# Will this change to a Trainium2 kernel pass its check?

The kernel runs 3 model parts in a row (ditxl, bertb, codegen350) on the 8 cores of one Trainium2 chip. It is written with Tile and Bass and kept as a source tree under src/, which a build step joins into one file. The check builds it, runs it in the instruction-level simulator with the race detector on, and compares the outputs with a reference. The source before the change passes.

## The change

~~~diff
--- a/src/bertb/config.py
+++ b/src/bertb/config.py
@@ -9,5 +9,5 @@
 B_V, B_O, G_A, B_A, B_DOWN, G_M, B_M, B_Q, B_K = 0, 6, 12, 18, 24, 30, 36, 42, 44
 C_GA, C_BA, C_UP, C_DOWN, ROWS = 46, 54, 62, 66, 74
 BROWS, WQKV, WO = 18, 20, 23
-WUP, WDN = (26, 28, 29, 30), (31, 32, 33, 35)
+WUP, WDN = (24, 25, 26, 27), (28, 30, 31, 32)
 
--- a/src/bertb/heads.py
+++ b/src/bertb/heads.py
@@ -2,10 +2,11 @@
 from src.bertb import config as c
 from src.bertb import qkv
 from src.ditxl.config import NT as N
-BASE = dict(pe=4 * N + 2, max=2 * N, row=2, exp=2 * N, pv=2, mix=4)
+BASE = dict(pe=4 * N + 4, max=2 * N, row=4, exp=2 * N, pv=2, mix=4)
+O_BANKS = (6, 7)
 def run(k):
     t, s, pe = k.t, k.s, k.pe
-    a = attn.Heads(c.NT, c.E, c.AUG, c.SCALE, qkv.BANKS, (6, 7), (t.b_qT0, t.b_qT1), (t.b_kT0, t.b_kT1), t.b_vA, t.b_pT, t.b_nmax, t.b_rec, t.b_mix, BASE)
+    a = attn.Heads(c.NT, c.E, c.AUG, c.SCALE, qkv.BANKS, O_BANKS, (t.b_qT0, t.b_qT1), (t.b_kT0, t.b_kT1), t.b_vA, t.b_pT, t.b_nmax, t.b_rec, t.b_mix, BASE)
     pe.wait_ge(s.bq_act, 2)
     pe.wait_ge(s.bq_dve, 2)
     for i in range(c.NT):
@@ -14,5 +15,6 @@
             pe.wait_ge(s.bq_act, 4)
         attn.s_tile(k, a, 0, i), attn.maximum(k, a, 0, i)
     pe.wait_ge(s.up_act, 10)
+    attn.row(k, a, 0, 0)
     attn.second_half(k, a)
 
--- a/src/codegen350/config.py
+++ b/src/codegen350/config.py
@@ -5,5 +5,5 @@
 EPS = 1e-5
 PIECE = 24
 GROUP = 8
-KEYS = (27, 34, 24, 25)
+KEYS = (34, 35, 29, 33)
 
--- a/src/common/attn.py
+++ b/src/common/attn.py
@@ -15,7 +15,7 @@
     elif h == 1 and i == 0:
         pe.wait_ge(s.at_max, b["max"] + n - 1)
     elif h == 1 and i == 1:
-        pe.wait_ge(s.at_row, b["row"] + 1)
+        pe.wait_ge(s.at_row, b["row"] + 1 + (n > 4))
     elif h == 1:
         pe.wait_ge(s.at_exp, b["exp"] + i - 1)
     r = i if h == 0 else n + 1 + 2 * i
@@ -26,28 +26,42 @@
 def maximum(k, a, h, i):
     s, dve, n = k.s, k.dve, a.n
     r = i if h == 0 else n + 1 + 2 * i
-    dve.wait_ge(s.at_pe, a.b["pe"] + r + 1)
+    dve.wait_ge(s.at_pe, a.b["pe"] + seen(a, r))
     dve.reduce_max(a.nmax[:, h * n + i : h * n + i + 1], slot(k, a, r)[:, : 128 * n], axis=AX.X, negate=True).then_inc(s.at_max, 1)
-def row(k, a, h):
+def parts(a):
+    return (0, 4, a.n) if a.n > 4 else (0, 0, a.n)
+def row(k, a, h, p):
     s, pe, n, b = k.s, k.pe, a.n, a.b
     r = n if h == 0 else 3 * n + 1
-    pe.wait_ge(s.at_max, b["max"] + n * (h + 1))
-    if h == 1:
+    first, last = parts(a)[p : p + 2]
+    if p == 0 and h == 0:
+        pe.wait_ge(s.at_max, b["max"] + n - 2)
+    elif p == 0:
         pe.wait_ge(s.at_exp, b["exp"] + n - 1)
+    if first == last:
+        return
+    pe.wait_ge(s.at_max, b["max"] + n * h + last)
     ps = slot(k, a, r)
-    for i in range(n):
-        last = pe.matmul(ps[a.aug : a.aug + 1, 128 * i : 128 * i + 128], a.nmax[:, h * n + i : h * n + i + 1], k.t.ident[:], start=True, stop=True)
-    last.then_inc(s.at_pe, 1)
-def empty_row(k, a, h, engine):
+    for i in range(first, last):
+        mm = pe.matmul(ps[a.aug : a.aug + 1, 128 * i : 128 * i + 128], a.nmax[:, h * n + i : h * n + i + 1], k.t.ident[:], start=True, stop=True)
+    mm.then_inc(s.at_pe, 1)
+def empty_row(k, a, h, p, engine):
     n = a.n
     r = n if h == 0 else 3 * n + 1
-    engine.wait_ge(k.s.at_pe, a.b["pe"] + r + 1)
-    out, ps = a.qT[h][a.aug : a.aug + 1, :], slot(k, a, r)[a.aug : a.aug + 1, : 128 * n]
-    (engine.copy(out, ps) if engine is k.act else engine.tensor_copy(out, ps)).then_inc(k.s.at_row, 1)
+    first, last = (128 * x for x in parts(a)[p : p + 2])
+    if first == last:
+        return
+    engine.wait_ge(k.s.at_pe, a.b["pe"] + seen(a, r) - 1 + (p == 1))
+    out, ps = a.qT[h][a.aug : a.aug + 1, first:last], slot(k, a, r)[a.aug : a.aug + 1, first:last]
+    done = engine.copy(out, ps) if engine is k.act else engine.tensor_copy(out, ps)
+    done.then_inc(k.s.at_row, 1)
+def seen(a, r):
+    more = a.n > 4
+    return r + 1 + more * ((r >= a.n) + (r >= 3 * a.n + 1))
 def t_tile(k, a, h, i):
     s, pe, n, b = k.s, k.pe, a.n, a.b
     if i == 0:
-        pe.wait_ge(s.at_row, b["row"] + h + 1)
+        pe.wait_ge(s.at_row, b["row"] + (h + 1) * (1 + (n > 4)))
     if h == 0:
         pe.wait_ge(s.at_max, b["max"] + n + i)
     elif i == 1:
@@ -62,7 +76,7 @@
 def exp(k, a, h, i):
     s, act, n = k.s, k.act, a.n
     r = n + 2 + 2 * i if h == 0 else 3 * n + 2 + i
-    act.wait_ge(s.at_pe, a.b["pe"] + r + 1)
+    act.wait_ge(s.at_pe, a.b["pe"] + seen(a, r))
     act.activation(a.pT[:, h, i, :], slot(k, a, r)[:, : 128 * n], ACT.Exp, scale=a.scale).then_inc(s.at_exp, 1)
 def pv(k, a, h, i):
     s, pe, n = k.s, k.pe, a.n
@@ -84,8 +98,8 @@
     dve.tensor_mul(a.mix[:, :, a.e * h : a.e * h + a.e], o[:, :, : a.e], a.rec[:].to_broadcast([128, n, a.e])).then_inc(s.at_mix, 1)
 def second_half(k, a):
     n = a.n
-    row(k, a, 0)
-    empty_row(k, a, 0, k.act)
+    row(k, a, 0, 1)
+    empty_row(k, a, 0, 1, k.act)
     for i in range(n):
         s_tile(k, a, 1, i)
         maximum(k, a, 1, i)
@@ -93,15 +107,18 @@
         exp(k, a, 0, i)
         if i:
             pv(k, a, 0, i - 1)
-    row(k, a, 1)
-    empty_row(k, a, 1, k.dve)
+    row(k, a, 1, 0)
+    empty_row(k, a, 1, 0, k.dve)
     pv(k, a, 0, n - 1)
-    finish(k, a, 0)
+    row(k, a, 1, 1)
+    empty_row(k, a, 1, 1, k.dve)
     for i in range(n):
         t_tile(k, a, 1, i)
         exp(k, a, 1, i)
         if i:
             pv(k, a, 1, i - 1)
+        else:
+            finish(k, a, 0)
     pv(k, a, 1, n - 1)
     finish(k, a, 1)
 
--- a/src/common/sems.py
+++ b/src/common/sems.py
@@ -1,6 +1,6 @@
 from src.common.stream import NAMES as STREAM
 DITXL = (
-    "w_q w_v b1_pe b1_dve rows_m rows_1 rows_d co_pe co_dve md_pe md_act md_dve md_h md_ha x_m1 x_m2 sd_pe sd_dve sd_act x_st ln_nm ln_ev ln_evd ln_tp qk_pe qk_act qk_dve qv_pe qv_act qt_pe qt_act qt_dve own_pe own_dve "
+    "w_q w_v b1_pe b1_dve rows_m rows_1 rows_d co_pe co_dve md_pe md_act md_dve md_h md_ha x_m1 x_m2 sd_st sd_ag sd_act ln_nm ln_ev ln_evd ln_tp qk_pe qk_act qk_dve qv_pe qv_act qt_pe qt_act qt_dve own_pe own_dve "
     "x_mix0 x_mix1 op_pe op_dve op_act x_h2_00 x_h2_01 x_h2_02 x_h2_10 x_h2_11 x_h2_12 up_pe up_act dn_pe dn_dve "
     "x_ff_00 x_ff_01 x_ff_02 x_ff_10 x_ff_11 x_ff_12 rd_pe rd_dve "
     "ro_pe ro_act x_y0_0 x_y0_1"
@@ -11,5 +11,5 @@
 CODEGEN350 = (
     "rows_c cr_pe cr_dve ck_pe ck_act ck_dve x_hand_c cl_pe cl_dve cl_act cq_pe cq_dve cq_act cs_pe cs_dve cs_act cf_pe cf_act cf_dve x_part x_out"
 ).split()
-NAMES = ["su_pool", "su_fix", "enda", "got0", "end", "got1", "late_q", "late_f", "late_v", "sent", "sent_ff", "sent0", "own0", "sent1", "own1", "at_pe", "at_max", "at_row", "at_exp", "at_pv", "at_mix", *DITXL, *BERTB, *CODEGEN350, *STREAM]
+NAMES = ["su_pool", "su_fix", "enda", "got0", "end", "got1", "end2", "late_q", "late_f", "late_v", "sent", "sent_ff", "sent0", "own0", "sent1", "own1", "at_pe", "at_max", "at_row", "at_exp", "at_pv", "at_mix", *DITXL, *BERTB, *CODEGEN350, *STREAM]
 
--- a/src/ditxl/config.py
+++ b/src/ditxl/config.py
@@ -11,5 +11,5 @@
 AUG = 96
 M1, M2 = 18, 36
 B_MOD, B_O, B_DOWN, B_V, B_UP, B_Q, B_K, ROWS = 0, 36, 45, 54, 63, 68, 70, 72
-XO, WM1, X, WK, WM2, WO, WUP, WDN, LOADS = 0, 2, 4, 10, 11, 13, 15, 16, 18
+WM1, X, WK, WO, WM2, XO, WUP, WDN, LOADS = 0, 2, 8, 9, 11, 13, 15, 16, 18
 
--- a/src/ditxl/heads.py
+++ b/src/ditxl/heads.py
@@ -1,4 +1,5 @@
 from src.common import attn
+from src.common.warm import warm
 from src.ditxl import config as c
 from src.ditxl import columns, mod, qkv
 def heads(k):
@@ -11,25 +12,31 @@
     bank = a.o_banks[1]
     qkv.tokens(k)
     columns.columns(k, 4)
-    columns.second_biases(k)
     qkv.turn(k, 0)
+    qkv.empty_turn(k, k.act, 0, 0), qkv.empty_turn(k, k.dve, 1, 0)
+    qkv.turn(k, 1)
+    qkv.empty_turn(k, k.act, 0, 1), qkv.empty_turn(k, k.act, 1, 1)
+    pe.wait_ge(s.qt_dve, 1)
+    tile(0)
     pe.wait_ge(s.co_dve, 1)
     qkv.v(k, 0)
-    pe.wait_ge(s.qt_act, 1)
-    pe.wait_ge(s.qt_dve, 1)
-    tile(0)
-    qkv.turn(k, 1)
-    qkv.v(k, 1)
     pe.wait_ge(s.qt_act, 2)
     tile(1)
-    pe.wait_ge(s.qt_dve, 2)
+    pe.wait_ge(s.qt_act, 3)
     tile(2)
+    qkv.v(k, 1)
+    tile(3)
     pe.wait_ge(s.qv_act, 2)
     mod.second_sums(k, bank)
-    tile(3)
     mod.second_rest(k, bank)
+    warm(k, a.o_banks[0], 1)
     tile(4)
+    columns.second_biases(k)
     mod.second_rows(k, bank)
+    attn.row(k, a, 0, 0)
+    attn.empty_row(k, a, 0, 0, k.act)
+    warm(k, a.o_banks[0], 2)
     tile(5)
+    warm(k, a.o_banks[0], 2)
     attn.second_half(k, a)
 
--- a/src/ditxl/ln1.py
+++ b/src/ditxl/ln1.py
@@ -1,15 +1,12 @@
 from src.common.kernel import ALU, BF
-from src.common.stream import RING
 from src.ditxl import config as c
+from src.ditxl.stats import moments, rstd
 def scale(k, j):
     t, s, dve = k.t, k.s, k.dve
-    i = c.X + j
-    dve.wait_ge(k.ring[i % RING], 16 * (i // RING + 1))
-    if j == 0:
-        dve.wait_ge(s.sd_act, 2)
+    dve.wait_ge(s.sd_act, 2 * j + 2)
     if j >= 3:
         dve.wait_ge(s.ln_tp, j - 2)
-    dve.tensor_scalar(t.d_xh[:, j % 3, :], t.d_x[:, j, :], t.d_mc[:, j, 0:1], t.d_rs[:, j : j + 1], ALU.subtract, ALU.mult).then_inc(s.ln_nm, 1)
+    dve.tensor_scalar(t.d_xh[:, j % 3, :], t.d_x[:, j, :], t.d_mv[:, j, 0:1], t.d_rs[:, j : j + 1], ALU.subtract, ALU.mult).then_inc(s.ln_nm, 1)
 def turn(k, j):
     t, s, pe = k.t, k.s, k.pe
     pe.wait_ge(s.ln_nm, j + 1)
@@ -29,4 +26,17 @@
     act.copy(out[:, 8, :], slot[:, 8, :]).then_inc(s.ln_ev, 1)
     dve.wait_ge(s.ln_tp, j + 1)
     dve.tensor_copy(out[:, 4:8, :], slot[:, 4:8, :]).then_inc(s.ln_evd, 1)
+def ln1(k, first, total):
+    moments(k, 0), rstd(k, 0)
+    first()
+    moments(k, 1), rstd(k, 1)
+    for j in range(c.NT):
+        scale(k, j), turn(k, j)
+        if j + 2 < c.NT:
+            moments(k, j + 2), rstd(k, j + 2)
+        if j:
+            empty(k, j - 1)
+        if j == c.NT - 2:
+            total()
+    empty(k, c.NT - 1)
 
--- a/src/ditxl/load.py
+++ b/src/ditxl/load.py
@@ -25,20 +25,19 @@
 ROW_DMAS = 8
 def first(k):
     t, g = k.t, lambda n: k.ins["ditxl_" + n]
-    x, xr = g("x").rearrange("(p j) d -> p j d", j=c.NT), g("x").rearrange("(h r l) d -> r h l d", h=2, r=8)
-    wm, one = g("w_mod"), 128 * c.M1
-    issue_by_rank(k, c.XO, 2, lambda r: [(t.d_xo[c.L * h : c.L * (h + 1), :], xr[r, h]) for h in range(2)])
+    x, wm, one = g("x").rearrange("(p j) d -> p j d", j=c.NT), g("w_mod"), 128 * c.M1
     issue(k, c.WM1, [(t.d_wm1[:], wm[0:128, :one]), (t.d_wm1b[:], wm[128:144, :one])])
     issue(k, c.X, [(t.d_x[:, j, :], x[:, j, :]) for j in range(c.NT)])
     issue(k, c.WK, [(t.d_wqkv[:, 1], g("w_k").rearrange("(k p) n -> p k n", p=128))])
 def second(k):
     t, g = k.t, lambda n: k.ins["ditxl_" + n]
     kp = lambda w: w.rearrange("(k p) n -> p k n", p=128)
-    wm, one = g("w_mod"), 128 * c.M1
+    wm, one, wo, wdn = g("w_mod"), 128 * c.M1, kp(g("w_o")), g("w_down")
+    xr = g("x").rearrange("(h r l) d -> r h l d", h=2, r=8)
+    issue(k, c.WO, [(t.d_wo[:, :5, :], wo[:, :5, :]), (t.d_wo[:, 5:, :], wo[:, 5:, :])])
     k.sp.wait_ge(k.s.md_h, 6)
     k.sp.wait_ge(k.s.md_ha, 3)
     issue(k, c.WM2, [(t.d_wm2[:], wm[0:128, one:]), (t.d_wm2b[:], wm[128:144, one:])])
-    wo, wdn = kp(g("w_o")), g("w_down")
-    issue(k, c.WO, [(t.d_wo[:, :5, :], wo[:, :5, :]), (t.d_wo[:, 5:, :], wo[:, 5:, :]), (t.d_wup[:], kp(g("w_up"))),
-                    (t.d_wdn[:, :4, :], kp(wdn[0:512, :])), (t.d_wdn[:64, 4, :], wdn[512:576, :])])
+    issue_by_rank(k, c.XO, 2, lambda r: [(t.d_xo[c.L * h : c.L * (h + 1), :], xr[r, h]) for h in range(2)])
+    issue(k, c.WUP, [(t.d_wup[:], kp(g("w_up"))), (t.d_wdn[:, :4, :], kp(wdn[0:512, :])), (t.d_wdn[:64, 4, :], wdn[512:576, :])])
 
--- a/src/ditxl/own.py
+++ b/src/ditxl/own.py
@@ -1,8 +1,11 @@
 from src.common.kernel import ALU, BF
+from src.common.stream import RING
 from src.ditxl import config as c
 def own_rows(k, bank):
     t, s, pe, dve = k.t, k.s, k.pe, k.dve
     pe.wait_ge(s.at_exp, 2 * c.NT)
+    for i in (c.XO, c.XO + 1):
+        pe.wait_ge(k.ring[i % RING], 16 * (i // RING + 1))
     ps = k.bank(bank, dt=BF)[:, : c.KC * 2 * c.L].rearrange("p (f h l) -> p f h l", h=2, l=c.L)
     for f in range(c.KC):
         last = pe.transpose(ps[:, f].rearrange("p h l -> p (h l)"), t.d_xo[:, 128 * f : 128 * f + 128], t.ident[: 2 * c.L, : 2 * c.L])
--- a/src/ditxl/plan.py
+++ b/src/ditxl/plan.py
@@ -13,8 +13,7 @@
         ("d_sh1", col, F32, "ln1", "qkv"), ("d_sc1", col, F32, "ln1", "qkv"),
         ("d_m2", [128, M2], F32, "qkv", "attn"), ("d_m2r", [M2, 128], F32, "qkv", "attn"),
         ("d_mod", [128, 4, KC], F32, "attn", "nout"), ("d_mbo", col, F32, "attn", "oproj"), ("d_mbd", col, F32, "attn", "nout"),
-        ("d_st", [2 * L, 3, 6], F32, "ln1", "ln1"), ("d_mv", [2 * L, 2], F32, "ln1", "ln1"), ("d_sr", [2, 2 * L], F32, "ln1", "ln1"),
-        ("d_sra", [2, 2, 8, L], F32, "load", "ln1"), ("d_mc", [128, NT, 2], F32, "ln1", "ln1"), ("d_rs", [128, NT], F32, "ln1", "ln1"),
+        ("d_st", [128, NT, 3, 6], F32, "ln1", "ln1"), ("d_mv", [128, NT, 2], F32, "ln1", "ln1"), ("d_rs", [128, NT], F32, "ln1", "ln1"),
         ("d_nmax", [128, 2 * NT], BF, "attn", "attn"), ("d_rec", [128, NT, 1], F32, "attn", "attn"),
     )
 def early(at):
--- a/src/ditxl/qkv.py
+++ b/src/ditxl/qkv.py
@@ -41,26 +41,27 @@
     act.wait_ge(s.qv_pe, u + 1)
     act.copy(t.d_vA[:, 3 * u : 3 * u + 3, :, : c.E], ps[:, :432].rearrange("p (i h e) -> p i h e", i=3, h=2)).then_inc(s.qv_act, 1)
 def turn(k, h):
-    t, s, pe, act, dve = k.t, k.s, k.pe, k.act, k.dve
+    t, s, pe = k.t, k.s, k.pe
     pe.wait_ge(s.qk_act, 3)
     pe.wait_ge(s.qk_dve, 3)
-    if h == 1:
-        pe.wait_ge(s.qt_act, 1)
     for i in range(2):
+        if (h, i) == (1, 1):
+            pe.wait_ge(s.qt_act, 1)
         ps = k.bank(TURN_BANK[h][i], 2)
         for n in range(c.NT):
             at = 144 * i + c.E * h
             last = pe.matmul(ps[: c.E, 128 * n : 128 * n + 128], t.d_qk[:, n, at : at + c.E], t.ident[:], start=True, stop=True)
         last.then_inc(s.qt_pe, 1)
-    q, kk = (t.d_qT0, t.d_qT1)[h], (t.d_kT0, t.d_kT1)[h]
-    col = lambda at: t.d_cols[: c.E, at + h : at + h + 1]
-    act.wait_ge(s.co_dve, 1)
-    act.wait_ge(s.su_fix, FIXED)
-    act.wait_ge(s.qt_pe, 2 * h + 1)
-    act.activation(q[: c.E, :], k.bank(TURN_BANK[h][0], 2)[: c.E, : c.T], ACT.Identity, bias=col(c.B_Q)).then_inc(s.qt_act, 1)
-    if h == 0:
-        dve.wait_ge(s.su_fix, FIXED)
-        dve.wait_ge(s.co_dve, 1)
-    dve.wait_ge(s.qt_pe, 2 * h + 2)
-    dve.tensor_scalar(kk[: c.E, :], k.bank(TURN_BANK[h][1], 2)[: c.E, : c.T], col(c.B_K), None, ALU.add).then_inc(s.qt_dve, 1)
+def empty_turn(k, engine, i, h):
+    t, s = k.t, k.s
+    out = ((t.d_qT0, t.d_qT1), (t.d_kT0, t.d_kT1))[i][h][: c.E, :]
+    at = (c.B_Q, c.B_K)[i] + h
+    ps, bias = k.bank(TURN_BANK[h][i], 2)[: c.E, : c.T], t.d_cols[: c.E, at : at + 1]
+    engine.wait_ge(s.co_dve, 1)
+    engine.wait_ge(s.su_fix, FIXED)
+    engine.wait_ge(s.qt_pe, 2 * h + i + 1)
+    if engine is k.act:
+        engine.activation(out, ps, ACT.Identity, bias=bias).then_inc(s.qt_act, 1)
+    else:
+        engine.tensor_scalar(out, ps, bias, None, ALU.add).then_inc(s.qt_dve, 1)
 
--- a/src/ditxl/stats.py
+++ b/src/ditxl/stats.py
@@ -1,39 +1,22 @@
-from src.common import exchange
 from src.common.kernel import ACT
 from src.common.setup import IDENT
 from src.common.stream import RING
 from src.ditxl import config as c
-def own(k, bank):
-    t, s, pe, dve = k.t, k.s, k.pe, k.dve
-    for i in (c.XO, c.XO + 1):
-        dve.wait_ge(k.ring[i % RING], 16 * (i // RING + 1))
+def moments(k, j):
+    t, s, dve = k.t, k.s, k.dve
+    i = c.X + j
+    dve.wait_ge(k.ring[i % RING], 16 * (i // RING + 1))
     for b in range(3):
-        last = dve.bn_stats(t.d_st[:, b, :], t.d_xo[:, 384 * b : 384 * b + 384])
-    last.then_inc(s.sd_dve, 1)
-    dve.wait_ge(s.sd_dve, 1)
-    dve.bn_aggr(t.d_mv[:], t.d_st[:]).then_inc(s.sd_dve, 1)
-    ps = k.bank(bank)[:2, : 2 * c.L]
-    pe.wait_ge(s.su_pool, IDENT + 1)
-    pe.wait_ge(s.sd_dve, 2)
-    pe.matmul(ps, t.d_mv[:], t.ident_f[: 2 * c.L, : 2 * c.L], start=True, stop=True).then_inc(s.sd_pe, 1)
-    dve.wait_ge(s.sd_pe, 1)
-    dve.tensor_copy(t.d_sr[:], ps).then_inc(s.sd_dve, 1)
-    k.pool.wait_ge(s.sd_dve, 3)
-    exchange.gather(k, t.d_sra[:], t.d_sr[:].rearrange("p (h l) -> p h l", h=2), s.x_st, "R p h l -> S p h R l")
-def columns(k, bank):
-    t, s, pe, dve, act = k.t, k.s, k.pe, k.dve, k.act
-    rows = t.d_sra[:].rearrange("p h r (a j) -> p (h r) a j", j=c.NT)
-    ps = k.bank(bank)[:, : 2 * c.NT]
-    pe.wait_ge(s.x_st, exchange.RECV)
-    pe.wait_ge(s.sd_dve, 3)
-    for j in range(c.NT):
-        last = pe.matmul(ps[:, 2 * j : 2 * j + 2], rows[:, :, :, j], t.ident_f[:2, :2], start=True, stop=True)
-    last.then_inc(s.sd_pe, 1)
-    dve.wait_ge(s.sd_pe, 2)
-    dve.tensor_copy(t.d_mc[:].rearrange("p j s -> p (j s)"), ps).then_inc(s.sd_dve, 1)
-    act.wait_ge(s.su_pool, IDENT + 3)
-    act.wait_ge(s.sd_dve, 4)
-    act.activation(t.d_rs[:], t.d_mc[:, :, 1], ACT.Ln, bias=t.eps6[:]).then_inc(s.sd_act, 1)
-    act.wait_ge(s.sd_act, 1)
-    act.activation(t.d_rs[:], t.d_rs[:], ACT.Exp, scale=-0.5).then_inc(s.sd_act, 1)
+        dve.bn_stats(t.d_st[:, j, b, :], t.d_x[:, j, 384 * b : 384 * b + 384]).then_inc(s.sd_st, 1)
+    dve.wait_ge(s.sd_st, 3 * j + 3)
+    dve.bn_aggr(t.d_mv[:, j, :], t.d_st[:, j, :, :]).then_inc(s.sd_ag, 1)
+def rstd(k, j):
+    t, s, act = k.t, k.s, k.act
+    out = t.d_rs[:, j : j + 1]
+    if j == 0:
+        act.wait_ge(s.su_pool, IDENT + 3)
+    act.wait_ge(s.sd_ag, j + 1)
+    act.activation(out, t.d_mv[:, j, 1:2], ACT.Ln, bias=t.eps6[:]).then_inc(s.sd_act, 1)
+    act.wait_ge(s.sd_act, 2 * j + 1)
+    act.activation(out, out, ACT.Exp, scale=-0.5).then_inc(s.sd_act, 1)
 
--- a/src/plan.py
+++ b/src/plan.py
@@ -42,6 +42,7 @@
 assert FREE >= 0, FREE
 BEFORE = {"c_row", "c_cs", "c_one", "c_csc", "c_swap", "c_rot"}
 BOTH = {"c_rot4", "c_hrow", "c_first", "c_fr", "c_bdn", "c_p", "c_k0", "c_k1", "c_k2", "c_k3", "c_ya", "c_nm"}
-LAST = {n for n, *_ in C_CONSTS + C_VALUES + C_WEIGHTS + C_WQKV + C_ACTS + K0 + K1 + K2 + K3 if n not in BEFORE} | {"ident", "ones", "eps5", "b_cols", "b_y", "b_out"}
+SUM = {"c_part", "c_pr", "c_blk", "c_y", "ident"}
+LAST = {n for n, *_ in C_CONSTS + C_VALUES + C_WEIGHTS + C_WQKV + C_ACTS + K0 + K1 + K2 + K3 if n not in BEFORE | SUM} | {"c_part"} | {"ident", "ones", "eps5", "b_cols", "b_y", "b_out"}
 FIRST = {n for n, *_ in PLAN if not n.startswith("c_")} - {"b_out"} | BEFORE | BOTH
 
--- a/src/schedule.py
+++ b/src/schedule.py
@@ -8,29 +8,20 @@
 from src.codegen350 import qkv as cqkv
 from src import stream_order as stream
 from src.codegen350.load import LATE
-from src.plan import FIRST, LAST
+from src.plan import FIRST, LAST, SUM
 from src.common import exchange, setup
 from src.common.warm import warm
-from src.ditxl import columns, down, heads, ln1, load, mod, oproj, out, own, qkv, stats, up
+from src.ditxl import columns, down, heads, ln1, load, mod, oproj, out, own, qkv, up
 BF, ACT = mybir.dt.bfloat16, mybir.ActivationFunctionType
 def start(k):
     k.act.preload_act_table_set("exp_and_others")
     setup.constants(k)
     load.early(k)
     qkv.fixed(k)
-    stats.own(k, 6)
     mod.silu(k, 7)
     k.act.preload_act_table_set("natural_log_exp_and_others")
-    columns.first_biases(k, 5)
-    mod.first(k, 7)
-    warm(k, 4, 8)
-    stats.columns(k, 6)
-    for j in range(7):
-        if j < 6:
-            ln1.scale(k, j), ln1.turn(k, j)
-        if j:
-            ln1.empty(k, j - 1)
-    mod.first_total(k, 7)
+    columns.first_biases(k, 6)
+    ln1.ln1(k, lambda: mod.first(k, 7), lambda: mod.first_total(k, 7))
     mod.apply_first(k)
 def ditxl(k):
     heads.run(k)
@@ -42,8 +33,6 @@
     warm(k, 7, 5)
     oproj.project(k, 0), oproj.ln2_start(k, 0), oproj.ln2_end(k, 0), oproj.send_h2(k, 0)
     oproj.project(k, 1)
-    keys.turns(k, 0, (1, 2, 3, 6))
-    keys.turned(k, k.pe, 4)
     up.up(k, 0, 0)
     oproj.ln2_start(k, 1)
     up.up(k, 0, 1)
@@ -65,6 +54,9 @@
     bheads.run(k)
     boproj.send_mix(k, 8)
     down.down(k, 1, 0, 5)
+    k.pe.wait_ge(k.s.at_mix, 8)
+    keys.turns(k, 0, (0, 4, 5))
+    keys.turned(k, k.pe, 3)
     boproj.project(k)
     down.down(k, 1, 5, 7)
     boproj.ln_start(k)
@@ -73,10 +65,10 @@
     k.act.preload_act_table(ACT.Gelu_apprx_tanh)
     ff.up(k), ff.residual(k)
     k.act.preload_act_table_set("natural_log_exp_and_others")
-    keys.turns(k, 4, (0, 6, 7))
+    keys.turns(k, 3, (0, 6, 7))
     ff.down(k)
     rot.ranks(k), rot.masks(k)
-    keys.turned(k, k.pe, 7)
+    keys.turned(k, k.pe, 6)
     ff.ln(k)
     cqkv.hand_over(k)
     k.pe.wait_ge(k.s.bd_act, 5)
@@ -89,7 +81,9 @@
     k.pe.wait_ge(k.s.bd_act, 5)
     k.pe.wait_ge(k.s.ro_act, 2)
     k.pe.wait_ge(k.s.cr_dve, rot.COLUMNS)
-    keys.turns(k, 7, (6, 7, 3, 4, 5))
+    keys.turns(k, 6, (6, 7, 3, 4, 5))
+    keys.turned(k, k.pe, 7)
+    keys.turns(k, 11, (6,))
 def codegen350(k):
     bout.rows(k)
     keys.turned(k, k.pe, 12)
@@ -101,7 +95,7 @@
     scores.exps(k)
     scores.values(k)
     cff.gelu(k)
-    cff.share(k), cff.finish(k)
+    cff.share(k)
 def program(k):
     tc, nc, s, t = k.tc, k.nc, k.s, k.t
     k.y0, k.y1 = nc.dram_tensor("y0_rows", [768, 1152], BF), nc.dram_tensor("y1_rows", [384, 768], BF)
@@ -126,10 +120,14 @@
     store((k.outs[0][:, :], k.y0[:, :]))
     with tc.tile_critical(name="codegen350", done={(s.end, 1): used(LAST) + [k.psum[:]], (s.got1, 1): [k.y1[:, :]]}):
         codegen350(k)
+        k.dve.memset(t.c_nm[:], 0.0).then_inc(s.end, 1)
         exchange.wait_rank0(k.sp, [s.x_y1_0], 1, s.sent1, s.own1)
         k.sp.nop().then_inc(s.got1, 1)
-        k.pool.wait_ge(s.x_out, exchange.RECV)
-        k.pool.wait_ge(s.sent, 17 * exchange.SENT)
-        k.pool.memset(t.c_nm[:], 0.0).then_inc(s.end, 1)
-    store((k.outs[1][:, :], k.y1[:, :]), (k.outs[2].rearrange("t (r f) -> t r f", r=8), t.c_y[:]))
+    store((k.outs[1][:, :], k.y1[:, :]))
+    with tc.tile_critical(name="sum", done={(s.end2, 1): used(SUM) + [k.psum[:]]}):
+        cff.finish(k)
+        k.sp.wait_ge(s.x_out, exchange.RECV)
+        k.sp.nop().then_inc(s.end2, 1)
+        k.pool.wait_ge(s.sent, 16 * exchange.SENT)
+    store((k.outs[2].rearrange("t (r f) -> t r f", r=8), t.c_y[:]))
 
--- a/src/stream_order.py
+++ b/src/stream_order.py
@@ -10,25 +10,27 @@
     b.rows(k)
     b.first(k)
     g.rows(k)
-    g.keys(k, 2), g.keys(k, 3)
+    b.up(k, 0), b.up(k, 1)
     wait(s.x_mix0, RECV)
     wait(s.at_pv, 2)
-    b.up(k, 0), g.keys(k, 0)
+    b.up(k, 2)
     wait(s.x_h2_02, RECV)
-    b.up(k, 1), b.up(k, 2)
+    b.up(k, 3), b.down(k, 0), g.keys(k, 2)
     wait(s.x_hand1, RECV)
     wait(s.op_pe, 10)
-    b.up(k, 3), b.down(k, 0), b.down(k, 1), b.down(k, 2)
+    b.down(k, 1), b.down(k, 2)
+    wait(s.x_bmix, RECV)
     wait(s.rd_pe, 3)
     b.down(k, 3)
-    wait(s.x_bmix, RECV)
+    g.keys(k, 3), g.keys(k, 0)
+    wait(s.bo_pe, 3)
+    g.qkv(k)
     wait(s.up_pe, 10)
     wait(s.dn_pe, 18)
     g.keys(k, 1)
-    wait(s.bo_pe, 3)
-    g.qkv(k)
     wait(s.bu_pe, 3)
     g.ff(k)
+    wait(s.x_hand_c, RECV)
     wait(s.bd_pe, 2)
     g.values(k, 0), g.values(k, 1)
     wait(s.rd_pe, 6)
~~~

## Review

The first question is how src/schedule.py orders the phases of start and ditxl and where keys.turns stands before the change.

~~~text
$ cat -n src/schedule.py | sed -n '1,80p'
1	from concourse import mybir
2	from src.bertb import ff, qkv as bqkv
3	from src.bertb import heads as bheads
4	from src.bertb import oproj as boproj
5	from src.bertb import out as bout
6	from src.codegen350 import ff as cff
7	from src.codegen350 import keys, rot, scores
8	from src.codegen350 import qkv as cqkv
9	from src import stream_order as stream
10	from src.codegen350.load import LATE
11	from src.plan import FIRST, LAST
12	from src.common import exchange, setup
13	from src.common.warm import warm
14	from src.ditxl import columns, down, heads, ln1, load, mod, oproj, out, own, qkv, stats, up
15	BF, ACT = mybir.dt.bfloat16, mybir.ActivationFunctionType
16	def start(k):
17	    k.act.preload_act_table_set("exp_and_others")
18	    setup.constants(k)
19	    load.early(k)
20	    qkv.fixed(k)
21	    stats.own(k, 6)
22	    mod.silu(k, 7)
23	    k.act.preload_act_table_set("natural_log_exp_and_others")
24	    columns.first_biases(k, 5)
25	    mod.first(k, 7)
26	    warm(k, 4, 8)
27	    stats.columns(k, 6)
28	    for j in range(7):
29	        if j < 6:
30	            ln1.scale(k, j), ln1.turn(k, j)
31	        if j:
32	            ln1.empty(k, j - 1)
33	    mod.first_total(k, 7)
34	    mod.apply_first(k)
35	def ditxl(k):
36	    heads.run(k)
37	    mod.second_total(k, 0)
38	    oproj.send_mix(k)
39	    warm(k, 6, 6)
40	    own.own_rows(k, 2)
41	    bqkv.columns(k, 6)
42	    warm(k, 7, 5)
43	    oproj.project(k, 0), oproj.ln2_start(k, 0), oproj.ln2_end(k, 0), oproj.send_h2(k, 0)
44	    oproj.project(k, 1)
45	    keys.turns(k, 0, (1, 2, 3, 6))
46	    keys.turned(k, k.pe, 4)
47	    up.up(k, 0, 0)
48	    oproj.ln2_start(k, 1)
49	    up.up(k, 0, 1)
50	    oproj.ln2_end(k, 1), oproj.send_h2(k, 1)
51	    k.act.preload_act_table(ACT.Gelu_apprx_tanh)
52	    up.up(k, 0, 2)
53	    down.residual(k, 0)
54	    down.down(k, 0, 0, 9)
55	    down.total(k, 0, 0), bqkv.hand_over(k, 0)
56	    up.up(k, 1, 0)
57	    down.total(k, 0, 1), bqkv.hand_over(k, 1)
58	    down.total(k, 0, 2)
59	    up.up(k, 1, 1), up.up(k, 1, 2)
60	    k.act.preload_act_table_set("natural_log_exp_and_others")
61	def bertb(k):
62	    bqkv.fixed(k)
63	    boproj.residual(k)
64	    bqkv.products(k), bqkv.empty(k)
65	    bheads.run(k)
66	    boproj.send_mix(k, 8)
67	    down.down(k, 1, 0, 5)
68	    boproj.project(k)
69	    down.down(k, 1, 5, 7)
70	    boproj.ln_start(k)
71	    down.down(k, 1, 7, 9)
72	    boproj.ln_end(k)
73	    k.act.preload_act_table(ACT.Gelu_apprx_tanh)
74	    ff.up(k), ff.residual(k)
75	    k.act.preload_act_table_set("natural_log_exp_and_others")
76	    keys.turns(k, 4, (0, 6, 7))
77	    ff.down(k)
78	    rot.ranks(k), rot.masks(k)
79	    keys.turned(k, k.pe, 7)
80	    ff.ln(k)
~~~

The lines gave the engine order of start and ditxl; keys.turns stood at line 45 with four banks. The next question is how src/common/stream.py maps stage numbers to ring semaphores, and whether reordering of stages can break its counts.

~~~text
$ grep -rnE . src/common/stream.py
1:RING = 8
2:NAMES = [f"stream{i}" for i in range(RING)]
3:def issue(k, first, loads):
4:    for i, (dst, src) in enumerate(loads, first):
5:        if i >= RING:
6:            k.sp.wait_ge(k.ring[i % RING], 16 * (i // RING))
7:        k.sp.dma_start(dst, src).then_inc(k.ring[i % RING], 16)
8:def issue_by_rank(k, first, count, loads_of):
9:    for i in range(first, first + count):
10:        if i >= RING:
11:            k.sp.wait_ge(k.ring[i % RING], 16 * (i // RING))
12:    for arm in k.sp.switch_core_id(n=128):
13:        for i, (dst, src) in enumerate(loads_of(arm.logical % 8), first):
14:            k.sp.dma_start(dst, src).then_inc(k.ring[i % RING], 16)
~~~

The ring counts need stage numbers of one ring slot to be issued in rising order, and KEYS and WUP/WDN refill stages 24 to 35. A hazard opens in attn: row part 0 increments at_pe before tile 5, while seen(a, 5) is 6. The question is how tile is defined in heads.

~~~text
$ cat -n src/ditxl/heads.py | sed -n '1,36p'
1	from src.common import attn
2	from src.ditxl import config as c
3	from src.ditxl import columns, mod, qkv
4	def heads(k):
5	    t = k.t
6	    zero = dict(pe=0, max=0, row=0, exp=0, pv=0, mix=0)
7	    return attn.Heads(c.NT, c.E, c.AUG, c.SCALE, (0, 2, 6), (4, 5), (t.d_qT0, t.d_qT1), (t.d_kT0, t.d_kT1), t.d_vA, t.d_pT, t.d_nmax, t.d_rec, t.d_mix, zero)
8	def run(k):
9	    a, s, pe = heads(k), k.s, k.pe
10	    tile = lambda i: (attn.s_tile(k, a, 0, i), attn.maximum(k, a, 0, i))
11	    bank = a.o_banks[1]
12	    qkv.tokens(k)
13	    columns.columns(k, 4)
14	    columns.second_biases(k)
15	    qkv.turn(k, 0)
16	    pe.wait_ge(s.co_dve, 1)
17	    qkv.v(k, 0)
18	    pe.wait_ge(s.qt_act, 1)
19	    pe.wait_ge(s.qt_dve, 1)
20	    tile(0)
21	    qkv.turn(k, 1)
22	    qkv.v(k, 1)
23	    pe.wait_ge(s.qt_act, 2)
24	    tile(1)
25	    pe.wait_ge(s.qt_dve, 2)
26	    tile(2)
27	    pe.wait_ge(s.qv_act, 2)
28	    mod.second_sums(k, bank)
29	    tile(3)
30	    mod.second_rest(k, bank)
31	    tile(4)
32	    mod.second_rows(k, bank)
33	    tile(5)
34	    attn.second_half(k, a)
~~~

The next question on this hazard is what s_tile, slot, maximum and row in src/common/attn.py increment and wait for, and which bank slot each uses.

~~~text
$ cat -n src/common/attn.py | sed -n '1,80p'
1	from src.common.kernel import ACT, ALU, AX
2	class Heads:
3	    def __init__(self, n, e, aug, scale, slots, o_banks, qT, kT, vA, pT, nmax, rec, mix, base):
4	        self.n, self.e, self.aug, self.scale, self.slots, self.o_banks = n, e, aug, scale, slots, o_banks
5	        self.qT, self.kT, self.vA, self.pT, self.nmax, self.rec, self.mix = qT, kT, vA, pT, nmax, rec, mix
6	        self.b = base
7	def slot(k, a, r):
8	    return k.bank(a.slots[r % 3], 2 if a.n > 4 else 1)
9	def spans(a):
10	    return [(x, min(512, 128 * a.n - x)) for x in range(0, 128 * a.n, 512)]
11	def s_tile(k, a, h, i):
12	    s, pe, n, b = k.s, k.pe, a.n, a.b
13	    if h == 0 and i >= 3:
14	        pe.wait_ge(s.at_max, b["max"] + i - 2)
15	    elif h == 1 and i == 0:
16	        pe.wait_ge(s.at_max, b["max"] + n - 1)
17	    elif h == 1 and i == 1:
18	        pe.wait_ge(s.at_row, b["row"] + 1)
19	    elif h == 1:
20	        pe.wait_ge(s.at_exp, b["exp"] + i - 1)
21	    r = i if h == 0 else n + 1 + 2 * i
22	    ps = slot(k, a, r)
23	    for x, w in spans(a):
24	        last = pe.matmul(ps[:, x : x + w], a.qT[h][:, 128 * i : 128 * i + 128], a.kT[h][:, x : x + w], start=True, stop=True)
25	    last.then_inc(s.at_pe, 1)
26	def maximum(k, a, h, i):
27	    s, dve, n = k.s, k.dve, a.n
28	    r = i if h == 0 else n + 1 + 2 * i
29	    dve.wait_ge(s.at_pe, a.b["pe"] + r + 1)
30	    dve.reduce_max(a.nmax[:, h * n + i : h * n + i + 1], slot(k, a, r)[:, : 128 * n], axis=AX.X, negate=True).then_inc(s.at_max, 1)
31	def row(k, a, h):
32	    s, pe, n, b = k.s, k.pe, a.n, a.b
33	    r = n if h == 0 else 3 * n + 1
34	    pe.wait_ge(s.at_max, b["max"] + n * (h + 1))
35	    if h == 1:
36	        pe.wait_ge(s.at_exp, b["exp"] + n - 1)
37	    ps = slot(k, a, r)
38	    for i in range(n):
39	        last = pe.matmul(ps[a.aug : a.aug + 1, 128 * i : 128 * i + 128], a.nmax[:, h * n + i : h * n + i + 1], k.t.ident[:], start=True, stop=True)
40	    last.then_inc(s.at_pe, 1)
41	def empty_row(k, a, h, engine):
42	    n = a.n
43	    r = n if h == 0 else 3 * n + 1
44	    engine.wait_ge(k.s.at_pe, a.b["pe"] + r + 1)
45	    out, ps = a.qT[h][a.aug : a.aug + 1, :], slot(k, a, r)[a.aug : a.aug + 1, : 128 * n]
46	    (engine.copy(out, ps) if engine is k.act else engine.tensor_copy(out, ps)).then_inc(k.s.at_row, 1)
47	def t_tile(k, a, h, i):
48	    s, pe, n, b = k.s, k.pe, a.n, a.b
49	    if i == 0:
50	        pe.wait_ge(s.at_row, b["row"] + h + 1)
51	    if h == 0:
52	        pe.wait_ge(s.at_max, b["max"] + n + i)
53	    elif i == 1:
54	        pe.wait_ge(s.at_exp, b["exp"] + n)
55	    elif i >= 3:
56	        pe.wait_ge(s.at_exp, b["exp"] + n + i - 2)
57	    r = n + 2 + 2 * i if h == 0 else 3 * n + 2 + i
58	    ps = slot(k, a, r)
59	    for x, w in spans(a):
60	        last = pe.matmul(ps[:, x : x + w], a.kT[h][:, 128 * i : 128 * i + 128], a.qT[h][:, x : x + w], start=True, stop=True)
61	    last.then_inc(s.at_pe, 1)
62	def exp(k, a, h, i):
63	    s, act, n = k.s, k.act, a.n
64	    r = n + 2 + 2 * i if h == 0 else 3 * n + 2 + i
65	    act.wait_ge(s.at_pe, a.b["pe"] + r + 1)
66	    act.activation(a.pT[:, h, i, :], slot(k, a, r)[:, : 128 * n], ACT.Exp, scale=a.scale).then_inc(s.at_exp, 1)
67	def pv(k, a, h, i):
68	    s, pe, n = k.s, k.pe, a.n
69	    pe.wait_ge(s.at_exp, a.b["exp"] + h * n + i + 1)
70	    w = a.e + 1
71	    o = k.bank(a.o_banks[h])
72	    for j in range(n):
73	        last = pe.matmul(o[:, w * j : w * j + w], a.pT[:, h, i, 128 * j : 128 * j + 128], a.vA[:, i, h, :w], start=i == 0 and j == 0, stop=i == n - 1, skip_group_check=True)
74	    if i == n - 1:
75	        last.then_inc(s.at_pv, 1)
76	def finish(k, a, h):
77	    s, dve, n, w = k.s, k.dve, a.n, a.e + 1
78	    o = k.bank(a.o_banks[h])[:, : n * w].rearrange("p (j w) -> p j w", w=w)
79	    dve.wait_ge(s.at_pv, a.b["pv"] + h + 1)
80	    if h == 1:
~~~

The lines show that PE issues at_pe 1 to 5 with tiles 0 to 4, 6 with row part 0 and 7 with tile 5, while maximum 5 would wait for 6. The next question is how sends increment the semaphore sent in src/common/exchange.py.

~~~text
$ grep -rnE . src/common/exchange.py
1:from concourse.replica_groups import CoreAddress, get_dma_mask_from_physical, logical_to_physical_core_id
2:RECV = 16
3:SENT = 16
4:TO0 = 4
5:def gather(k, every, mine, sem, pattern, **sizes):
6:    k.pool.remote_dma_broadcast_einops(every, mine, sem, k.s.sent, repeat=pattern, sizes=sizes or None)
7:def scatter(k, every, mine, sem, pattern, sent=None):
8:    k.pool.remote_dma_broadcast_einops(every, mine, sem, sent or k.s.sent, rearrange=pattern)
9:def to_rank0(k, dst_of, src, sem, sent, own):
10:    for arm in k.pool.switch_core_id(n=128):
11:        rank = arm.logical % 8
12:        if rank == 0:
13:            k.pool.dma_start(dst_of(0), src).then_inc(own, 16)
14:            continue
15:        here = logical_to_physical_core_id(arm.logical)
16:        there = logical_to_physical_core_id(arm.logical - rank)
17:        mask, engines = get_dma_mask_from_physical(here, there), 0
18:        for bit in range(16):
19:            if mask >> bit & 1 and bin(engines).count("1") < TO0:
20:                engines |= 1 << bit
21:        peer = CoreAddress.from_physical(there)
22:        k.pool.remote_dma(dst_of(rank), src, sem, sent, peer.pnc, peer.rid, engines)
23:def wait_rank0(engine, sems, sends, sent, own):
24:    for arm in engine.switch_core_id(n=128):
25:        if arm.logical % 8:
26:            engine.wait_ge(sent, sends * TO0)
27:            continue
28:        engine.wait_ge(own, 16 * sends)
29:        for sem in sems:
30:            engine.wait_ge(sem, 7 * TO0)
~~~

exchange.py sets SENT = 16; gather, and scatter unless it is given another semaphore, pass s.sent to the remote DMA. The next listing gives places in src that start an exchange, for the wait on sent.

~~~text
$ grep -rnE 'exchange\.|def warm|s\.sent|sd_|x_st|matmul\(k\.bank|ident\b.*wait' src
src/ditxl/down.py:16:            dve.wait_ge(s.sent_ff, 3 * exchange.SENT)
src/ditxl/down.py:32:            exchange.scatter(k, (t.d_pr0, t.d_pr1)[u][:, :, f, :], t.d_part[:, :, f, :], getattr(s, f"x_ff_{u}{p}"), "R p S m l -> S p R m l", s.sent_ff)
src/ditxl/down.py:40:    pe.wait_ge(getattr(s, f"x_ff_{u}{p}"), exchange.RECV)
src/ditxl/stats.py:12:    last.then_inc(s.sd_dve, 1)
src/ditxl/stats.py:13:    dve.wait_ge(s.sd_dve, 1)
src/ditxl/stats.py:14:    dve.bn_aggr(t.d_mv[:], t.d_st[:]).then_inc(s.sd_dve, 1)
src/ditxl/stats.py:17:    pe.wait_ge(s.sd_dve, 2)
src/ditxl/stats.py:18:    pe.matmul(ps, t.d_mv[:], t.ident_f[: 2 * c.L, : 2 * c.L], start=True, stop=True).then_inc(s.sd_pe, 1)
src/ditxl/stats.py:19:    dve.wait_ge(s.sd_pe, 1)
src/ditxl/stats.py:20:    dve.tensor_copy(t.d_sr[:], ps).then_inc(s.sd_dve, 1)
src/ditxl/stats.py:21:    k.pool.wait_ge(s.sd_dve, 3)
src/ditxl/stats.py:22:    exchange.gather(k, t.d_sra[:], t.d_sr[:].rearrange("p (h l) -> p h l", h=2), s.x_st, "R p h l -> S p h R l")
src/ditxl/stats.py:27:    pe.wait_ge(s.x_st, exchange.RECV)
src/ditxl/stats.py:28:    pe.wait_ge(s.sd_dve, 3)
src/ditxl/stats.py:31:    last.then_inc(s.sd_pe, 1)
src/ditxl/stats.py:32:    dve.wait_ge(s.sd_pe, 2)
src/ditxl/stats.py:33:    dve.tensor_copy(t.d_mc[:].rearrange("p j s -> p (j s)"), ps).then_inc(s.sd_dve, 1)
src/ditxl/stats.py:35:    act.wait_ge(s.sd_dve, 4)
src/ditxl/stats.py:36:    act.activation(t.d_rs[:], t.d_mc[:, :, 1], ACT.Ln, bias=t.eps6[:]).then_inc(s.sd_act, 1)
src/ditxl/stats.py:37:    act.wait_ge(s.sd_act, 1)
src/ditxl/stats.py:38:    act.activation(t.d_rs[:], t.d_rs[:], ACT.Exp, scale=-0.5).then_inc(s.sd_act, 1)
src/ditxl/mod.py:45:    pe.wait_ge(sem, exchange.RECV)
src/ditxl/mod.py:48:        last = pe.matmul(k.bank(bank)[:, :n], every[:, r, :], t.ident_f[:n, :n], start=r == 0, stop=r == 7)
src/ditxl/mod.py:55:    exchange.gather(k, t.d_m1a[:], t.d_m1r[:], k.s.x_m1, "R b f -> S b R f")
src/ditxl/mod.py:85:    exchange.gather(k, t.d_m2a[:], t.d_m2r[:], k.s.x_m2, "R b f -> S b R f")
src/ditxl/up.py:12:    pe.wait_ge(getattr(s, f"x_h2_{u}{p}"), exchange.RECV)
src/ditxl/up.py:15:            last = pe.matmul(k.bank(BANKS[m])[:n, :384], t.d_wup[:, j, 128 * m : 128 * m + n], (t.d_h2a0, t.d_h2a1)[u][:, :, j, :], start=j == 0, stop=j == c.KC - 1)
src/ditxl/qkv.py:23:            last = pe.matmul(k.bank(TILE_BANK[n])[:, :288], t.d_hT[:, j, 128 * n : 128 * n + 128], t.d_wqkv[:, 0:2, j, :], start=j == 0, stop=j == c.KC - 1)
src/ditxl/out.py:17:    exchange.to_rank0(k, lambda r: k.y0[384 * h + c.L * r : 384 * h + c.L * (r + 1), :], t.d_out[:, u, :], (s.x_y0_0, s.x_y0_1)[u], s.sent0, s.own0)
src/ditxl/ln1.py:9:        dve.wait_ge(s.sd_act, 2)
src/ditxl/oproj.py:14:        exchange.scatter(k, t.d_mr[:, u], t.d_mix[64 * h : 64 * h + 64], (s.x_mix0, s.x_mix1)[u], "R (S a) j f -> S (a j) R f")
src/ditxl/oproj.py:19:    pe.wait_ge((s.x_mix0, s.x_mix1)[u], exchange.RECV)
src/ditxl/oproj.py:58:        exchange.gather(k, (t.d_h2a0, t.d_h2a1)[u][:, :, f, :], t.d_h2[:, u, f, :], getattr(s, f"x_h2_{u}{p}"), "R p k l -> S p R k l")
src/schedule.py:124:        exchange.wait_rank0(k.sp, [s.x_y0_0, s.x_y0_1], 2, s.sent0, s.own0)
src/schedule.py:129:        exchange.wait_rank0(k.sp, [s.x_y1_0], 1, s.sent1, s.own1)
src/schedule.py:131:        k.pool.wait_ge(s.x_out, exchange.RECV)
src/schedule.py:132:        k.pool.wait_ge(s.sent, 17 * exchange.SENT)
src/common/warm.py:1:def warm(k, bank, n):
src/common/warm.py:4:        k.pe.matmul(k.bank(bank), k.t.ident[:], rhs, start=True, stop=True)
src/common/exchange.py:6:    k.pool.remote_dma_broadcast_einops(every, mine, sem, k.s.sent, repeat=pattern, sizes=sizes or None)
(53 lines in all)
~~~

Back to the attention hazard: the next question is whether mod.second_rows puts any DVE wait between row part 0 and tile 5.

~~~text
$ cat -n src/ditxl/mod.py | sed -n '35,95p'
35	def rows(k, ps, n, mine, out, pe_at, dve_at):
36	    t, s, pe, dve = k.t, k.s, k.pe, k.dve
37	    pe.wait_ge(s.md_dve, dve_at + 1)
38	    pe.wait_ge(s.su_pool, IDENT + 1)
39	    pe.matmul(ps[:n, :128], mine[:], t.ident_f[:], start=True, stop=True).then_inc(s.md_pe, 1)
40	    dve.wait_ge(s.md_pe, pe_at + 2)
41	    dve.tensor_copy(out[:], ps[:n, :128]).then_inc(s.md_dve, 1)
42	    k.pool.wait_ge(s.md_dve, dve_at + 2)
43	def total(k, bank, n, every, sem, dve_at):
44	    t, s, pe = k.t, k.s, k.pe
45	    pe.wait_ge(sem, exchange.RECV)
46	    pe.wait_ge(s.md_dve, dve_at + 2)
47	    for r in range(8):
48	        last = pe.matmul(k.bank(bank)[:, :n], every[:, r, :], t.ident_f[:n, :n], start=r == 0, stop=r == 7)
49	    last.then_inc(s.md_pe, 1)
50	def first(k, bank):
51	    t, ps = k.t, k.bank(bank)
52	    sums(k, ps, t.d_wm1, range(c.M1), c.WM1)
53	    rest(k, ps, t.d_wm1b, c.M1, c.WM1 + 1, t.d_m1, 1)
54	    rows(k, ps, c.M1, t.d_m1, t.d_m1r, 1, 3)
55	    exchange.gather(k, t.d_m1a[:], t.d_m1r[:], k.s.x_m1, "R b f -> S b R f")
56	def first_total(k, bank):
57	    t, s, dve = k.t, k.s, k.dve
58	    total(k, bank, c.M1, t.d_m1a, s.x_m1, 3)
59	    ps = k.bank(bank)
60	    dve.wait_ge(s.md_pe, 4)
61	    dve.wait_ge(s.b1_dve, 1)
62	    dve.tensor_add(t.d_sh1[:], ps[:, 0:9], t.d_b1[:, 0:9]).then_inc(s.md_dve, 1)
63	    dve.tensor_add(t.d_sc1[:], ps[:, 9:18], t.d_b1[:, 9:18]).then_inc(s.md_dve, 1)
64	def apply_first(k):
65	    t, s, dve, act = k.t, k.s, k.dve, k.act
66	    dve.wait_ge(s.md_dve, 7)
67	    dve.wait_ge(s.ln_ev, c.NT)
68	    dve.wait_ge(s.ln_evd, c.NT)
69	    act.wait_ge(s.md_dve, 7)
70	    act.wait_ge(s.ln_ev, c.NT)
71	    act.wait_ge(s.ln_evd, c.NT)
72	    for j in range(c.KC):
73	        sc, sh = t.d_sc1[:, j : j + 1], t.d_sh1[:, j : j + 1]
74	        if j % 3 == 2:
75	            act.activation(t.d_hT[:, j, :], t.d_xT[:, j, :], ACT.Identity, bias=sh, scale=sc).then_inc(s.md_ha, 1)
76	        else:
77	            dve.tensor_scalar(t.d_hT[:, j, :], t.d_xT[:, j, :], sc, sh, ALU.mult, ALU.add).then_inc(s.md_h, 1)
78	def second_sums(k, bank):
79	    sums(k, k.bank(bank), k.t.d_wm2, range(c.M2), c.WM2)
80	def second_rest(k, bank):
81	    rest(k, k.bank(bank), k.t.d_wm2b, c.M2, c.WM2 + 1, k.t.d_m2, 4)
82	def second_rows(k, bank):
83	    t = k.t
84	    rows(k, k.bank(bank), c.M2, t.d_m2, t.d_m2r, 4, 7)
85	    exchange.gather(k, t.d_m2a[:], t.d_m2r[:], k.s.x_m2, "R b f -> S b R f")
86	def second_total(k, bank):
87	    t, s, dve = k.t, k.s, k.dve
88	    total(k, bank, c.M2, t.d_m2a, s.x_m2, 7)
89	    b = t.d_cols
90	    dve.wait_ge(s.md_pe, 7)
91	    dve.wait_ge(s.co_dve, 3)
92	    dve.tensor_add(t.d_mod[:].rearrange("p m f -> p (m f)"), k.bank(bank)[:, : c.M2], t.d_bm[:]).then_inc(s.md_dve, 1)
93	    dve.wait_ge(s.md_dve, 10)
94	    dve.tensor_mul(t.d_mbo[:], t.d_mod[:, 0, :], b[:, c.B_O : c.B_O + 9]).then_inc(s.md_dve, 1)
95	    dve.tensor_mul(t.d_mbd[:], t.d_mod[:, 3, :], b[:, c.B_DOWN : c.B_DOWN + 9]).then_inc(s.md_dve, 1)
~~~

The mod lines gave DVE waits on md, b1, ln and co semaphores, none on at_pe. The next question is which banks ditxl down uses, since keys.turns now takes banks 0, 4 and 5 after down blocks 0 to 4.

~~~text
$ grep -rnE 'bank|BANK' src
src/main.py:25:    with nc.psum_tensor("banks", [128, 4096], mybir.dt.float32) as psum:
src/ditxl/down.py:5:BANKS = ((0, 4, 5), (1, 2, 3))
src/ditxl/down.py:6:SUM_BANKS = ((0, 4, 5), (1, 2, 3))
src/ditxl/down.py:20:        ps = k.bank(BANKS[u][m % 3])[:, :384]
src/ditxl/down.py:38:    ps = k.bank(SUM_BANKS[u][p])[:, : 3 * c.L]
src/ditxl/stats.py:6:def own(k, bank):
src/ditxl/stats.py:15:    ps = k.bank(bank)[:2, : 2 * c.L]
src/ditxl/stats.py:23:def columns(k, bank):
src/ditxl/stats.py:26:    ps = k.bank(bank)[:, : 2 * c.NT]
src/ditxl/columns.py:4:def first_biases(k, bank):
src/ditxl/columns.py:7:    ps = k.bank(bank, dt=BF)[:, : c.M1]
src/ditxl/columns.py:12:def columns(k, bank):
src/ditxl/columns.py:15:    ps = k.bank(bank, dt=BF)[:, : c.ROWS]
src/ditxl/mod.py:6:def silu(k, bank):
src/ditxl/mod.py:10:    ps = k.bank(bank, dt=BF)[:, :2]
src/ditxl/mod.py:43:def total(k, bank, n, every, sem, dve_at):
src/ditxl/mod.py:48:        last = pe.matmul(k.bank(bank)[:, :n], every[:, r, :], t.ident_f[:n, :n], start=r == 0, stop=r == 7)
src/ditxl/mod.py:50:def first(k, bank):
src/ditxl/mod.py:51:    t, ps = k.t, k.bank(bank)
src/ditxl/mod.py:56:def first_total(k, bank):
src/ditxl/mod.py:58:    total(k, bank, c.M1, t.d_m1a, s.x_m1, 3)
src/ditxl/mod.py:59:    ps = k.bank(bank)
src/ditxl/mod.py:78:def second_sums(k, bank):
src/ditxl/mod.py:79:    sums(k, k.bank(bank), k.t.d_wm2, range(c.M2), c.WM2)
src/ditxl/mod.py:80:def second_rest(k, bank):
src/ditxl/mod.py:81:    rest(k, k.bank(bank), k.t.d_wm2b, c.M2, c.WM2 + 1, k.t.d_m2, 4)
src/ditxl/mod.py:82:def second_rows(k, bank):
src/ditxl/mod.py:84:    rows(k, k.bank(bank), c.M2, t.d_m2, t.d_m2r, 4, 7)
src/ditxl/mod.py:86:def second_total(k, bank):
src/ditxl/mod.py:88:    total(k, bank, c.M2, t.d_m2a, s.x_m2, 7)
src/ditxl/mod.py:92:    dve.tensor_add(t.d_mod[:].rearrange("p m f -> p (m f)"), k.bank(bank)[:, : c.M2], t.d_bm[:]).then_inc(s.md_dve, 1)
src/ditxl/own.py:3:def own_rows(k, bank):
src/ditxl/own.py:6:    ps = k.bank(bank, dt=BF)[:, : c.KC * 2 * c.L].rearrange("p (f h l) -> p f h l", h=2, l=c.L)
src/ditxl/up.py:5:BANKS = (1, 2, 3, 6, 7)
src/ditxl/up.py:15:            last = pe.matmul(k.bank(BANKS[m])[:n, :384], t.d_wup[:, j, 128 * m : 128 * m + n], (t.d_h2a0, t.d_h2a1)[u][:, :, j, :], start=j == 0, stop=j == c.KC - 1)
src/ditxl/up.py:24:        act.activation(t.d_hid[:n, m, :], k.bank(BANKS[m])[:n, :384], ACT.Gelu_apprx_tanh, bias=t.d_cols[:n, c.B_UP + m : c.B_UP + m + 1]).then_inc(s.up_act, 1)
src/ditxl/qkv.py:4:TILE_BANK = (6, 7, 0, 1, 2, 3)
src/ditxl/qkv.py:5:V_BANK = (4, 5)
src/ditxl/qkv.py:6:TURN_BANK = ((6, 0), (2, 6))
src/ditxl/qkv.py:23:            last = pe.matmul(k.bank(TILE_BANK[n])[:, :288], t.d_hT[:, j, 128 * n : 128 * n + 128], t.d_wqkv[:, 0:2, j, :], start=j == 0, stop=j == c.KC - 1)
(118 lines in all)
~~~

Down round 1 uses banks 1, 2 and 3. The remaining question on the attention hazard is whether src/common/warm.py holds a wait or an increment, since warm stands between row part 0 and tile 5.

~~~text
$ grep -rnE . src/common/warm.py
1:def warm(k, bank, n):
2:    rhs = k.t.ident[:].unsqueeze(1).to_broadcast([128, 4, 128])
3:    for _ in range(n):
4:        k.pe.matmul(k.bank(bank), k.t.ident[:], rhs, start=True, stop=True)
~~~

The next question is what NT is in the bertb and ditxl config files, because parts and seen depend on n being above 4.

~~~text
$ grep -rnE 'NT\b.*=|^T\b|^D, |KEYS|RECV|bheads|O_BANKS|^BANKS' src
src/ditxl/down.py:5:BANKS = ((0, 4, 5), (1, 2, 3))
src/ditxl/down.py:40:    pe.wait_ge(getattr(s, f"x_ff_{u}{p}"), exchange.RECV)
src/ditxl/stats.py:27:    pe.wait_ge(s.x_st, exchange.RECV)
src/ditxl/config.py:1:D, T, E, FF = 1152, 768, 72, 4608
src/ditxl/config.py:3:NT = 6
src/ditxl/mod.py:45:    pe.wait_ge(sem, exchange.RECV)
src/ditxl/up.py:5:BANKS = (1, 2, 3, 6, 7)
src/ditxl/up.py:12:    pe.wait_ge(getattr(s, f"x_h2_{u}{p}"), exchange.RECV)
src/ditxl/load.py:28:    x, xr = g("x").rearrange("(p j) d -> p j d", j=c.NT), g("x").rearrange("(h r l) d -> r h l d", h=2, r=8)
src/ditxl/out.py:4:BANKS = ((0, 4), (1, 2))
src/ditxl/oproj.py:19:    pe.wait_ge((s.x_mix0, s.x_mix1)[u], exchange.RECV)
src/schedule.py:3:from src.bertb import heads as bheads
src/schedule.py:65:    bheads.run(k)
src/schedule.py:131:        k.pool.wait_ge(s.x_out, exchange.RECV)
src/common/arena.py:5:BANKS = 8
src/common/setup.py:15:IDENT = 4
src/common/exchange.py:2:RECV = 16
src/common/exchange.py:3:SENT = 16
src/stream_order.py:3:from src.common.exchange import RECV
src/stream_order.py:14:    wait(s.x_mix0, RECV)
src/stream_order.py:17:    wait(s.x_h2_02, RECV)
src/stream_order.py:19:    wait(s.x_hand1, RECV)
src/stream_order.py:24:    wait(s.x_bmix, RECV)
src/bertb/config.py:1:D, T, E, FF = 768, 384, 64, 3072
src/bertb/config.py:2:KC, NT, L = 6, 3, 48
src/bertb/qkv.py:6:BANKS = (0, 4, 5)
src/bertb/qkv.py:37:        pe.wait_ge((s.x_hand0, s.x_hand1)[p], exchange.RECV)
src/bertb/qkv.py:69:    act.copy(t.b_vA[:, :, :, : c.E], ps.rearrange("p (i h e) -> p i h e", i=c.NT, h=2)).then_inc(s.bq_act, 1)
src/bertb/oproj.py:18:    pe.wait_ge(s.x_bmix, exchange.RECV)
src/codegen350/ff.py:48:    pe.wait_ge(s.x_part, exchange.RECV)
src/codegen350/config.py:1:D, B, E = 1024, 96, 64
src/codegen350/config.py:8:KEYS = (27, 34, 24, 25)
src/codegen350/load.py:11:    issue(k, c.KEYS[i], [piece(k, "k_past", i, (k.t.c_k0, k.t.c_k1, k.t.c_k2, k.t.c_k3)[i])])
src/codegen350/qkv.py:5:BANKS = {"q": 0, "k": 4, "v": 5, "qr": 1, "kr": 2}
src/codegen350/qkv.py:12:    k.dve.wait_ge(s.x_hand_c, exchange.RECV)
src/codegen350/keys.py:17:        n = c.KEYS[first // c.PIECE]
~~~

NT is 6 in ditxl, so parts are 0 to 4 and 4 to 6, and warm neither waits nor increments. The remaining question for the check is whether maximum 5 meets its wait before tile 5 is written.

## Verdict

1. The change splits attn.row and calls part 0 in ditxl/heads.py before tile(5). On PE, at_pe becomes 5 after tiles 0 to 4, 6 after row part 0 and 7 after tile 5.
2. maximum(5) waits for seen(a, 5) = 5 + 1 + 0 = 6, because seen adds only from r >= a.n = 6. Before, tile 5 itself was increment 6 (attn.py lines 25 and 29).
3. Row part 0 now meets that wait. Between it and the matmuls of tile 5 stand warm, which has no semaphore, and a wait on at_max 3. The DVE waits in mod.rows end before the row, and empty_row is on ACT. DVE may read slot 5 % 3 = 2, banks 6 and 7, while PE writes them: a data race.
4. The later counts fit: row part 1 is 8, s_tile(1, 0) is 9 and t_tile(0, 0) is 10, as seen gives. bertb has NT = 3, so its part 0 is empty and at_pe base 28 fits.
5. Stages 24 to 35 are all used, and each ring slot is issued in rising order.
6. sent loses one gather, 17 to 16. Key turns on banks 0, 4, 5 follow at_mix 8; down round 1 uses banks 1, 2, 3.
7. Still open: how Tile orders the new section "sum" with its done list, and the banks in bertb oproj. Step 3 weighs most.

Forecast: data race.

## The check

~~~text
tile_stack_ditxl_bertb_codegen350.py: 43 modules, 1776 lines
E   concourse.bass_interp.WorkerRaceCondition: Worker process crashed during simulation: 1 (exit code 1), 2 (exit code 1), 3 (exit code 1), 4 (exit code 1), 5 (exit code 1), 6 (exit code 1), 7 (exit code 1), 8 (exit code 1)
E   Worker 1 raised bass_rust.PsumBankConflict: PSUM bank conflict (core 0): DVE READ(banks) and the earlier PE WRITE(banks) both use PSUM bank 6, partitions 0-31, and nothing orders them: the earlier instruction is PE instruction #325 and engine DVE is only synchronized with PE instructions through #322. Two engines may not access one 2048-byte PSUM bank within the same 32-partition quadrant at the same time, reads included and whether or not their bytes overlap (here partitions 0-127 on PE and 0-127 on DVE): the bank is one single-ported RAM per partition and the hardware does not arbitrate. On trn2 the NEFF runs to completion and NRT reports TRAINIUM_NC_ERROR_TYPE_PSUM_COLLISION (NRT_EXEC_COMPLETED_WITH_ERR, code 1004), a colliding read can return corrupted data and a colliding Activation or DVE write is mostly dropped; measured for every pairing of a PE write, an Activation read or write and a DVE read or write in one block, clean across quadrants and across banks. Order the two with a semaphore wait, or put them on different banks. (neuron-cc's scheduler fences such pairs, in a 
E   Prior Instruction I-2136 :  PE Matmult wait:S[at_max]>=3 out=[dt.float32@banks_set+3072:[[4096, 128], [1, 512]]] in=[dt.bfloat16@timed_kernel/d_kT0_150_set:[[768, 128], [1, 512]], dt.bfloat16@timed_kernel/d_qT0_148_set+640:[[768, 128], [1, 128]]] start_tensor_calc=True stop_tensor_calc=True tile_size=(128, 128) tile_position=(0, 0)  layer=timed_kernel
E   Current Instruction I-2139 : DVE TensorReduce wait:S[at_pe]>=6 out=[dt.bfloat16@timed_kernel/d_nmax_121_set+5:[[12, 128], [1, 1]]] in=[dt.float32@banks_set+3072:[[4096, 128], [1, 768]]] op=AluOpType.max axis=AxisListType.X negate=True  update:S[at_max]++1 layer=timed_kernel
E   Prior WRITE AP: PhysicalAccessPattern(ap=[[4096, 128], [1, 512]], offset=3072, dtype=dt.float32, dynamic_ap_info=None, memref='banks', memsetref='banks_set', shape_register=None, bass_ap=None)
E   Current READ AP: PhysicalAccessPattern(ap=[[4096, 128], [1, 768]], offset=3072, dtype=dt.float32, dynamic_ap_info=None, memref='banks', memsetref='banks_set', shape_register=None, bass_ap=None)
E   Prior Instruction Traceback:
E     File "test_sim_stack_ditxl_bertb_codegen350.py", line 1161, in test_tile_stack_ditxl_bertb_codegen350
E       _rtest()
E     File "test_sim_stack_ditxl_bertb_codegen350.py", line 867, in test_tile_stack_ditxl_bertb_codegen350
E       _ret = tile_stack_ditxl_bertb_codegen350_kernel(tc, ins, outs)
E     File "src/main.py:27, in tile_stack_ditxl_bertb_codegen350_kernel
E       schedule__program(k)
E     File "src/schedule.py:114, in schedule__program
E       schedule__ditxl(k)
E     File "src/schedule.py:27, in schedule__ditxl
E       ditxl_heads__run(k)
E     File "src/ditxl/heads.py:39, in ditxl_heads__run
E       tile(5)
E     File "src/ditxl/heads.py:11, in <lambda>
E       tile = lambda i: (common_attn__s_tile(k, a, 0, i), common_attn__maximum(k, a, 0, i))
E     File "src/common/attn.py:24, in common_attn__s_tile
E       last = pe.matmul(ps[:, x : x + w], a.qT[h][:, 128 * i : 128 * i + 128], a.kT[h][:, x : x + w], start=True, stop=True)
E   Current Instruction Traceback:
E     File "test_sim_stack_ditxl_bertb_codegen350.py", line 1161, in test_tile_stack_ditxl_bertb_codegen350
E       _rtest()
E     File "test_sim_stack_ditxl_bertb_codegen350.py", line 867, in test_tile_stack_ditxl_bertb_codegen350
E       _ret = tile_stack_ditxl_bertb_codegen350_kernel(tc, ins, outs)
E     File "src/main.py:27, in tile_stack_ditxl_bertb_codegen350_kernel
E       schedule__program(k)
E     File "src/schedule.py:114, in schedule__program
E       schedule__ditxl(k)
E     File "src/schedule.py:27, in schedule__ditxl
E       ditxl_heads__run(k)
E     File "src/ditxl/heads.py:39, in ditxl_heads__run
E       tile(5)
E     File "src/ditxl/heads.py:11, in <lambda>
E       tile = lambda i: (common_attn__s_tile(k, a, 0, i), common_attn__maximum(k, a, 0, i))
E     File "src/common/attn.py:30, in common_attn__maximum
E       dve.reduce_max(a.nmax[:, h * n + i : h * n + i + 1], common_attn__slot(k, a, r)[:, : 128 * n], axis=common_kernel__AX.X, negate=True).then_inc(s.at_max, 1)
E   (The other workers' errors are in this exception's `raised`, and on stderr.)
1 failed
~~~

## Finding the cause

The check ended in a PSUM conflict on bank 6 between tile 5 on PE and maximum 5 on DVE, which waited at_pe >= 6. The question for this run is whether counting row part 0 from tile 5 on removes it.

The message names bank 6: the PE Matmult of s_tile(5) (heads.py line 39, attn.py line 24) writes it and the DVE reduce_max of maximum(5) (attn.py line 30) reads it after at_pe >= 6, unordered. The change places attn.row(k, a, 0, 0) between tile(4) and tile(5). Tiles 0 to 4 make at_pe 5, row part 0 makes it 6 and tile 5 makes it 7. The new function seen adds the extra increment of part 0 only from r >= a.n, so with n = 6 seen(a, 5) is 6, and row part 0 releases maximum 5 before tile 5 is written. The extra increment must count from r = a.n - 1. Counts from r = 6 on stay as they are: 8 for row part 1 and 9 for s_tile(1, 0).

~~~diff
--- a/src/common/attn.py
+++ b/src/common/attn.py
@@ -57,7 +57,7 @@
     done.then_inc(k.s.at_row, 1)
 def seen(a, r):
     more = a.n > 4
-    return r + 1 + more * ((r >= a.n) + (r >= 3 * a.n + 1))
+    return r + 1 + more * ((r >= a.n - 1) + (r >= 3 * a.n + 1))
 def t_tile(k, a, h, i):
     s, pe, n, b = k.s, k.pe, a.n, a.b
     if i == 0:
~~~

maximum 5 will wait for at_pe >= 7, the increment of tile 5, and the conflict on bank 6 should go. Other waits keep their values, and bertb with NT = 3 is untouched. The check likely passes; a fault in the section "sum" or in the moved key turns remains the open risk.

~~~text
tile_stack_ditxl_bertb_codegen350.py: 43 modules, 1776 lines
Relative error of output 0 in the simulator: 2.491e-03
Relative error of output 1 in the simulator: 5.698e-03
Relative error of output 2 in the simulator: 7.306e-03
1 passed
~~~

## Why

In src/ditxl/heads.py the change puts attn.row part 0 between tile 4 and tile 5, so on PE at_pe reaches 6 with the row part and 7 with tile 5. In src/common/attn.py, seen(a, 5) still gave 6, because it added the extra increment only from r >= a.n, with n = 6. The DVE reduce_max of maximum 5 could thus start while PE wrote tile 5; the check stopped with PsumBankConflict on that pair, at bank 6. Changing only that bound to a.n - 1 made the check pass, which isolates the cause. In these runs, the maximum of tile 5 failed when it waited for one increment less than its own tile's, 6 with the change, and held when it waited for the count its tile reached, 7 in the version that passed.

Read before the verdict: src/schedule.py:1-80, src/ditxl/heads.py:1-36, src/common/attn.py:1-80, src/ditxl/mod.py:35-95.
